# Will this change to a Trainium2 kernel pass its check?

The kernel runs 3 model parts in a row (fnetb, mingru, cerebras) on the 8 cores of one Trainium2 chip. It is written with Tile and Bass and kept as a source tree under src/, which a build step joins into one file. The check builds it, runs it in the instruction-level simulator with the race detector on, and compares the outputs with a reference. The source before the change passes.

## The change

~~~diff
--- a/src/cerebras/softmax.py
+++ b/src/cerebras/softmax.py
@@ -8,7 +8,7 @@
         env.put(weights=[env.arena.take("cerebras.weights", i) for i in range(2)], new_weights={}, inverse={})
     weights = env.get("weights")[head]
     peak, fresh, total = small("peak"), small("fresh"), small("total")
-    nc.vector.reduce_max(peak[:], scores[:], axis=env.axis_x)
+    env.marks.set("scores", nc.vector.reduce_max(peak[:], scores[:], axis=env.axis_x))
     nc.vector.tensor_scalar(peak[:], peak[:], new[:], -1.0, ALU.max, ALU.mult)
     fourfold = scores[:].rearrange("p (i j) -> p j i", j=4).unsqueeze(2).broadcast_to([P, 4, 4, 32])
     nc.scalar.activation(weights[:], fourfold, ACT.Exp, bias=peak[:], accum_out=total[:])
--- a/src/common/consts.py
+++ b/src/common/consts.py
@@ -74,8 +74,9 @@
         nc, arena = self.env.nc, self.env.arena
         short = arena.take("const.place_short", parts=1)
         nc.vector.tensor_copy(short[:], self.place_row[:])
-        ps = arena.bank("place", 0, [9])
-        nc.tensor.matmul(ps[:], self.ones[:], short[:], start=True, stop=True)
-        self.place = arena.take("const.place")
-        nc.vector.tensor_copy(self.place[:], ps[:])
+        self.place_sums = arena.bank("place", 0, [9])
+        nc.tensor.matmul(self.place_sums[:], self.ones[:], short[:], start=True, stop=True)
+    def keep_place(self):
+        self.place = self.env.arena.take("const.place")
+        self.env.nc.vector.tensor_copy(self.place[:], self.place_sums[:])
 
--- a/src/common/outputs.py
+++ b/src/common/outputs.py
@@ -1,16 +1,19 @@
 from concourse import mybir
 from src.common.env import BF16, CORES, P
 from src.common.exchange import cores
+from src.common.ordering import wait_for
 def make_box(env, index):
     box = env.nc.dram_tensor(f"box_{index}", [P, CORES, env.outs[index].shape[1]], BF16)
     env.put(**{f"box_{index}": box})
     return box[:, :, :]
-def store_tokens(env, index, y):
+def store_tokens(env, index, y, mark=None):
     nc, box = env.nc, env.get(f"box_{index}")
     rows = env.outs[index].rearrange("(r p) d -> p r d", p=P)
     for _, rank in cores(env.tc, mybir.EngineType.SP):
         if rank == 0:
-            nc.sync.dma_start(out=rows[:, 0, :], in_=y)
+            first = nc.sync.dma_start(out=rows[:, 0, :], in_=y)
+            if mark:
+                wait_for(env, first.ins, env.marks[mark], "the queues are kept free until then")
             nc.sync.dma_start(out=rows[:, 1:, :], in_=box[:, 1:, :])
 def store_columns(env, index, y, box):
     nc = env.nc
--- a/src/schedule.py
+++ b/src/schedule.py
@@ -69,12 +69,13 @@
     ("m.load", mingru_loads.load_up_and_down),
     ("c.load", values_in(5, 9)),
     ("f.norm_b", norm_b),
+    ("m.place", lambda env: env.consts.keep_place()),
     ("warm", warm(8, 1)),
     ("m.norm_a", mingru_norm_a),
     ("m.scans", scans_and_ends),
     ("m.side", side_branch),
     ("m.weigh", weigh_scans),
-    ("c.keys", keys_turned(2, "aaaaaa")),
+    ("c.keys", keys_turned(2, "aaaaaaaa")),
     ("c.bias", cerebras_loads.pick_biases),
     ("warm", warm(10, 1)),
     ("m.start", start_states),
@@ -84,7 +85,8 @@
     ("m.finish", finish_scans),
     ("m.out", out_proj),
     ("hold", hold("m.theirs")),
-    ("m.norm_m", lambda env: mingru_norm_m(env, keys_turned(8, "aaaa"))),
+    ("c.keys", keys_turned(10, "aa")),
+    ("m.norm_m", lambda env: mingru_norm_m(env, keys_turned(12, "aaaa"))),
     ("c.load", keys_in(8, 12)),
     ("c.load", values_in(0, 5)),
     ("c.load", values_in(9, 11)),
@@ -92,16 +94,14 @@
     ("c.clear", clear_spread),
     ("m.down", mingru_down),
     ("c.clear", cerebras_norms.clear_slots),
-    ("c.keys", keys_turned(12, "aaaaaa")),
+    ("c.keys", keys_turned(16, "aaaaa")),
     ("c.hand_over", hand_over),
-    ("c.keys", keys_turned(18, "dadada")),
+    ("c.keys", keys_turned(21, "dad")),
     ("warm", warm(24)),
     ("c.norm_a", cerebras_norms.norm_a),
     ("hold", hold("x")),
     ("c.load", values_in(11, 12)),
     ("c.load", cerebras_loads.load_out),
-    ("f.store", lambda env: store_tokens(env, 0, env.get("y0")[:])),
-    ("m.store", lambda env: store_tokens(env, 1, env.get("y1")[:])),
     ("c.load", cerebras_loads.load_up),
     ("c.query", query_and_key),
     ("c.query", spread_query),
@@ -110,6 +110,8 @@
     ("c.scores", lambda env: scores(env, 0)),
     ("c.scores", lambda env: scores(env, 1)),
     ("c.softmax", lambda env: softmax(env, 0)),
+    ("f.store", lambda env: store_tokens(env, 0, env.get("y0")[:], "scores")),
+    ("m.store", lambda env: store_tokens(env, 1, env.get("y1")[:])),
     ("c.value", value),
     ("c.softmax", lambda env: softmax(env, 1)),
     ("c.weights", lambda env: spread_weights(env, 0)),
~~~

## Review

The diff moves two stores, the first behind a mark, delays the place copy, and regroups the key turns. The question is which order of steps src/schedule.py holds before the change, and which steps stand between the moved ones.

~~~text
$ cat -n src/schedule.py | sed -n '1,80p'
1	from src.cerebras import loads as cerebras_loads
2	from src.cerebras import norms as cerebras_norms
3	from src.cerebras.down import down as cerebras_down
4	from src.cerebras.finish import finish as cerebras_finish
5	from src.cerebras.up import up as cerebras_up
6	from src.cerebras.cache import load_keys, load_values, turn_keys
7	from src.cerebras.hand_over import hand_over
8	from src.cerebras.mix import mix, weighted_sum
9	from src.cerebras.out_proj import out_proj as cerebras_out
10	from src.cerebras.qkv import query_and_key, value
11	from src.cerebras.scores import clear_spread, new_scores, scores, spread_query
12	from src.cerebras.softmax import softmax, spread_weights
13	from src.common.env import ACT
14	from src.common.outputs import store_columns, store_tokens
15	from src.common.tables import load_table, warm_up
16	from src.common.vectors import spread_columns
17	from src.fnetb import loads as fnetb_loads
18	from src.fnetb.down import down as fnetb_down
19	from src.fnetb.norm_a import norm_a as fnetb_norm_a
20	from src.fnetb.norm_b import norm_b
21	from src.fnetb.transform import mix_time, mix_width, turn_time
22	from src.fnetb.up import up as fnetb_up
23	from src.mingru import loads as mingru_loads
24	from src.mingru.chain import scans_and_ends, start_states
25	from src.mingru.down import down as mingru_down
26	from src.mingru.gate_up import gate_up
27	from src.mingru.norm_a import norm_a as mingru_norm_a
28	from src.mingru.norm_m import norm_m as mingru_norm_m
29	from src.mingru.out_proj import out_proj
30	from src.mingru.recurrence import finish_scans, side_branch, weigh_scans
31	def keys_in(first, last):
32	    return lambda env: load_keys(env, range(first, last))
33	def keys_turned(first, engines):
34	    return lambda env: turn_keys(env, range(first, first + len(engines)), engines)
35	def values_in(first, last):
36	    return lambda env: load_values(env, range(first, last))
37	def hold(mark):
38	    return lambda env: env.stream.hold(mark)
39	def table(function):
40	    return lambda env: load_table(env, function)
41	def warm(products, turn=0):
42	    return lambda env: warm_up(env, products, turn)
43	STAGES = (
44	    ("f.load", fnetb_loads.load_transform),
45	    ("short", lambda env: env.stream.shorten()),
46	    ("f.load", fnetb_loads.load_up),
47	    ("f.load", fnetb_loads.load_down),
48	    ("m.load", mingru_loads.load_gates),
49	    ("warm", warm(36)),
50	    ("f.turn", turn_time),
51	    ("f.mix_time", mix_time),
52	    ("f.mix_width", mix_width),
53	    ("c.load", keys_in(0, 2)),
54	    ("m.load", mingru_loads.load_side_and_out),
55	    ("c.load", keys_in(2, 4)),
56	    ("m.load", mingru_loads.load_gate),
57	    ("c.load", keys_in(4, 7)),
58	    ("f.columns", lambda env: spread_columns(env, 0)),
59	    ("f.columns", lambda env: spread_columns(env, 1)),
60	    ("f.norm_a", fnetb_norm_a),
61	    ("table", table(ACT.Gelu_apprx_tanh)),
62	    ("f.up", fnetb_up),
63	    ("f.down", fnetb_down),
64	    ("f.rows", fnetb_loads.spread_rows),
65	    ("m.place", lambda env: env.consts.spread_place()),
66	    ("table", table(ACT.Silu)),
67	    ("c.keys", keys_turned(0, "aa")),
68	    ("f.columns", lambda env: spread_columns(env, 2)),
69	    ("m.load", mingru_loads.load_up_and_down),
70	    ("c.load", values_in(5, 9)),
71	    ("f.norm_b", norm_b),
72	    ("warm", warm(8, 1)),
73	    ("m.norm_a", mingru_norm_a),
74	    ("m.scans", scans_and_ends),
75	    ("m.side", side_branch),
76	    ("m.weigh", weigh_scans),
77	    ("c.keys", keys_turned(2, "aaaaaa")),
78	    ("c.bias", cerebras_loads.pick_biases),
79	    ("warm", warm(10, 1)),
80	    ("m.start", start_states),
~~~

The question is which steps of src/schedule.py follow line 80, and where the stores stood among them.

~~~text
$ cat -n src/schedule.py | sed -n '81,150p'
81	    ("c.load", keys_in(7, 8)),
82	    ("c.load", cerebras_loads.load_q),
83	    ("c.load", cerebras_loads.load_kv),
84	    ("m.finish", finish_scans),
85	    ("m.out", out_proj),
86	    ("hold", hold("m.theirs")),
87	    ("m.norm_m", lambda env: mingru_norm_m(env, keys_turned(8, "aaaa"))),
88	    ("c.load", keys_in(8, 12)),
89	    ("c.load", values_in(0, 5)),
90	    ("c.load", values_in(9, 11)),
91	    ("m.gate_up", gate_up),
92	    ("c.clear", clear_spread),
93	    ("m.down", mingru_down),
94	    ("c.clear", cerebras_norms.clear_slots),
95	    ("c.keys", keys_turned(12, "aaaaaa")),
96	    ("c.hand_over", hand_over),
97	    ("c.keys", keys_turned(18, "dadada")),
98	    ("warm", warm(24)),
99	    ("c.norm_a", cerebras_norms.norm_a),
100	    ("hold", hold("x")),
101	    ("c.load", values_in(11, 12)),
102	    ("c.load", cerebras_loads.load_out),
103	    ("f.store", lambda env: store_tokens(env, 0, env.get("y0")[:])),
104	    ("m.store", lambda env: store_tokens(env, 1, env.get("y1")[:])),
105	    ("c.load", cerebras_loads.load_up),
106	    ("c.query", query_and_key),
107	    ("c.query", spread_query),
108	    ("c.new", new_scores),
109	    ("table", table(ACT.Exp)),
110	    ("c.scores", lambda env: scores(env, 0)),
111	    ("c.scores", lambda env: scores(env, 1)),
112	    ("c.softmax", lambda env: softmax(env, 0)),
113	    ("c.value", value),
114	    ("c.softmax", lambda env: softmax(env, 1)),
115	    ("c.weights", lambda env: spread_weights(env, 0)),
116	    ("c.weights", lambda env: spread_weights(env, 1)),
117	    ("table", table(ACT.Gelu_apprx_tanh)),
118	    ("c.mix", lambda env: weighted_sum(env, 0)),
119	    ("c.mix", lambda env: weighted_sum(env, 1)),
120	    ("c.mix", mix),
121	    ("c.bias", cerebras_loads.spread_bias_down),
122	    ("warm", warm(28)),
123	    ("c.out", cerebras_out),
124	    ("warm", warm(50)),
125	    ("c.norm_m", cerebras_norms.norm_m),
126	    ("hold", hold("x2")),
127	    ("c.load", cerebras_loads.load_down),
128	    ("c.up", cerebras_up),
129	    ("c.down", cerebras_down),
130	    ("warm", warm(16)),
131	    ("c.sum", cerebras_finish),
132	    ("c.store", lambda env: store_columns(env, 2, env.get("y2")[:], env.arena.take("cerebras.box"))),
133	)
134	def run(env):
135	    with env.tc.manual_schedule():
136	        for name, stage in STAGES:
137	            with env.nc.named_scope(name):
138	                stage(env)
~~~

The diff stores a bank named place for later reading. The question is which lines of src/ take a PSUM bank, and which ones name the place or the marks.

~~~text
$ grep -rnE '\.bank\(|place|\.marks|wait_for' src
src/schedule.py:65:    ("m.place", lambda env: env.consts.spread_place()),
src/common/halves.py:11:            ps = env.arena.bank("other", c)
src/common/halves.py:21:        env.marks.set(mark, nc.gpsimd.tensor_copy(spot[:], theirs[:, 0:1]))
src/common/halves.py:24:        ps = env.arena.bank("own", c)[:, :CHUNK]
src/common/arena.py:17:    "columns": (7, 2, 3), "rows": (0, 1), "heads": (6,), "place": (7,),
src/common/arena.py:36:        return f"{name.replace('.', '_')}_{self.serial}"
src/common/stream.py:2:from src.common.ordering import wait_for
src/common/stream.py:14:        self.holder = self.env.marks[mark]
src/common/stream.py:23:            wait_for(self.env, section, self.holder, "the stream is held")
src/common/tables.py:5:    ps = env.arena.bank("warm", turn, [192])
src/common/consts.py:11:    "place_row": ("const", 1024, [9], F32),
src/common/consts.py:17:    "place_short": ("const", 7552, [9], BF16),
src/common/consts.py:18:    "place": ("const", 7584, [9], F32),
src/common/consts.py:26:def place_table():
src/common/consts.py:45:        self.load_place()
src/common/consts.py:63:    def load_place(self):
src/common/consts.py:65:        table = env.nc.inline_tensor(place_table(), name="places")
src/common/consts.py:68:        self.place_row = env.arena.take("const.place_row", parts=1)
src/common/consts.py:69:        sem = env.tc.alloc_semaphore("place")
src/common/consts.py:70:        with env.tc.tile_critical(done={(sem, 32): [self.place_row[:], self.x_own[:]]}):
src/common/consts.py:72:            env.nc.scalar.dma_start(out=self.place_row[:], in_=table[bass.ds(number, 1), :]).then_inc(sem, 16)
src/common/consts.py:73:    def spread_place(self):
src/common/consts.py:75:        short = arena.take("const.place_short", parts=1)
src/common/consts.py:76:        nc.vector.tensor_copy(short[:], self.place_row[:])
src/common/consts.py:77:        ps = arena.bank("place", 0, [9])
src/common/consts.py:79:        self.place = arena.take("const.place")
src/common/consts.py:80:        nc.vector.tensor_copy(self.place[:], ps[:])
src/common/vectors.py:41:    sums = env.arena.bank("columns", part, [count(COLUMNS[first:last])])
src/common/vectors.py:56:    turned = env.arena.bank("heads", 0, [2, 3], dtype=BF16)
src/common/vectors.py:64:        ps = env.arena.bank(purpose, turn, [step])
src/common/turns.py:5:    turned = env.arena.bank(purpose, turn, [len(blocks), rows], BF16)
src/common/turns.py:12:    turned = [env.arena.bank("turn", i, [(blocks + 1) // 2, P], BF16) for i in range(2)]
src/common/env.py:14:        self.marks = Marks()
src/common/pipeline.py:13:    return [env.arena.bank(purpose, i, shape) for i in range(len(BANKS[purpose]))]
src/common/ordering.py:3:def wait_for(env, later, earlier, why):
src/fnetb/norm_b.py:10:    env.marks.set("f.sums", add_halves(env, own, theirs, total))
src/fnetb/transform.py:15:    sums = [env.arena.bank("mix", j, [2, 256]) for j in range(3)]
src/fnetb/transform.py:27:    outs = [env.arena.bank("width", c) for c in range(2)]
src/mingru/chain.py:18:    nc, take, place = env.nc, env.arena.take, env.consts.place
src/mingru/chain.py:28:    nc.vector.tensor_scalar(ends[:, 1, :], either[:, 0, :], place[:, EVEN : EVEN + 1], None, ALU.mult)
(66 lines in all)
~~~

Answered: src/mingru/chain.py reads consts.place from line 18 on, after the new copy. The schedule showed table, c.keys (line 67), f.columns (line 68), m.load, c.load and f.norm_b between the place matmul and the new copy. Hazards: bank 7 shared by columns and place; key banks and slots. The question is how src/common/arena.py hands out banks and SBUF bytes.

~~~text
$ cat -n src/common/arena.py | sed -n '1,80p'
1	from math import prod
2	from concourse import bass
3	from src.common.env import BF16, F32, P
4	ZONES = {
5	    "const": (0, 8192),
6	    "key": (8192, 49152),
7	    "val": (57344, 49152),
8	    "wa": (106496, 36864),
9	    "wb": (143360, 36864),
10	    "act": (180224, 30720),
11	    "zero": (210944, 384),
12	}
13	SIZE = {BF16: 2, F32: 4}
14	BANK_BYTES = 2048
15	BANKS = {
16	    "time": (0, 1), "mix": (2, 3, 4), "width": (5, 6),
17	    "columns": (7, 2, 3), "rows": (0, 1), "heads": (6,), "place": (7,),
18	    "turn": (0, 1), "keys": (6, 7, 0, 1),
19	    "up": (0, 1, 2, 3), "gate": (0, 1), "update": (2, 3),
20	    "other": (2, 3), "own": (4, 5),
21	    "query": (0, 1), "key": (4, 5), "new": (6, 7), "scores": (2, 3), "value": (0, 1), "weights": (4, 5),
22	    "attended": (0, 1), "mixed": (6, 7), "out": (0,), "down": (4, 5, 6), "sum": (0,), "bias": (7,), "warm": (7, 1),
23	}
24	class Arena:
25	    def __init__(self, tc, stack, plans):
26	        self.sbuf = stack.enter_context(tc.tile_pool(name="arena", bufs=1))
27	        self.psum = stack.enter_context(tc.tile_pool(name="banks", bufs=1, space=bass.MemoryType.PSUM))
28	        self.small_pool = stack.enter_context(tc.tile_pool(name="small", bufs=2))
29	        self.plan = {f"{layer}.{name}": spec for layer, plan in plans.items() for name, spec in plan.items()}
30	        for name, (zone, at, shape, dtype, *copies) in self.plan.items():
31	            need = prod(shape) * SIZE[dtype] * (copies[0] if copies else 1)
32	            assert at % 32 == 0 and at + need <= ZONES[zone][1], f"{name} does not fit in zone {zone}: {at} + {need}"
33	        self.serial = 0
34	    def label(self, name):
35	        self.serial += 1
36	        return f"{name.replace('.', '_')}_{self.serial}"
37	    def take(self, name, copy=0, parts=P):
38	        zone, at, shape, dtype, *copies = self.plan[name]
39	        assert copy < (copies[0] if copies else 1)
40	        offset = ZONES[zone][0] + at + copy * prod(shape) * SIZE[dtype]
41	        label = self.label(name)
42	        return self.sbuf.tile([parts, *shape], dtype, name=label, tag=label, offset=offset)
43	    def take_all(self, name):
44	        return [self.take(name, i) for i in range(self.plan[name][4])]
45	    def bank(self, purpose, turn=0, shape=(512,), dtype=F32, parts=P):
46	        assert prod(shape) * SIZE[dtype] <= BANK_BYTES
47	        label = self.label(f"ps_{purpose}")
48	        bank = BANKS[purpose][turn % len(BANKS[purpose])]
49	        return self.psum.tile([parts, *shape], dtype, name=label, tag=label, offset=bank * BANK_BYTES)
50	    def small(self, tag, shape, dtype=F32, parts=P):
51	        return self.small_pool.tile([parts, *shape], dtype, name=tag, tag=tag)
~~~

Answered: src/common/arena.py places place in bank 7, columns in 7, 2, 3, keys in 6, 7, 0, 1, and warm in 7, 1, each by turn. The question is how the loads and turns of src/cerebras/cache.py bound the groups, chunks and slots, so that the turn of each key block is known.

~~~text
$ cat -n src/cerebras/cache.py | sed -n '1,75p'
1	from concourse import bass
2	from src.common.env import ACT, P
3	from src.common.turns import turn_blocks
4	QUADS = 4
5	FULL = 8
6	KEY_CHUNKS = (8, 4)
7	RAW = [("raw_key", 0), ("raw_key", 1), ("raw_key", 2), ("raw_key", 3), ("raw_val", 0), ("raw_val", 1), ("raw_val", 2),
8	       ("raw_key", 0), ("raw_wa", 0), ("raw_wa", 1), ("raw_wa", 2), ("raw_wa", 3)]
9	def one_head(env, source, shared):
10	    parity = env.consts.parity(env.nc.sync)
11	    if shared:
12	        return source[bass.ds(parity * 64, 64), 1:2, :, :].rearrange("n o t e -> (n o) t e")
13	    return source[:, bass.ds(parity * 2, 1), :, :].rearrange("n o t e -> (n o) t e")
14	def load_values(env, chunks):
15	    n = 4 * QUADS
16	    for chunk in chunks:
17	        tile = env.arena.take("cerebras.values", chunk)
18	        env.live.setdefault("values", {})[chunk] = tile
19	        shared = chunk >= FULL
20	        first = n * (chunk - FULL * shared)
21	        head = one_head(env, env.ins["cerebras_v_past"], shared)[first : first + n]
22	        rows = head.rearrange("(g s) (i j) e -> s i g (j e)", s=4, j=4)
23	        env.stream.load(tile, [(tile[s * 32 : (s + 1) * 32].rearrange("p g j e -> p g (j e)"), rows[s]) for s in range(4)])
24	def load_keys(env, chunks):
25	    for chunk in chunks:
26	        name, slot = RAW[chunk]
27	        tile = env.arena.take(f"cerebras.{name}", slot)
28	        env.live.setdefault("raw_keys", {})[chunk] = tile
29	        shared = chunk >= KEY_CHUNKS[0]
30	        head = one_head(env, env.ins["cerebras_k_past"], shared)
31	        if shared:
32	            first = 16 * (chunk - KEY_CHUNKS[0])
33	            pieces = [(tile[h * 64 : (h + 1) * 64], head[:, h * 64 + first : h * 64 + first + 16, :]) for h in range(2)]
34	        else:
35	            pieces = [(tile[:], head[:, 16 * chunk : 16 * (chunk + 1), :])]
36	        env.stream.load(tile, pieces)
37	def turn_keys(env, groups, engines):
38	    keys, raw = env.live.setdefault("keys", {}), env.get("raw_keys")
39	    for group, engine in zip(groups, engines, strict=True):
40	        chunk, half = divmod(group, 2)
41	        head = int(chunk >= KEY_CHUNKS[0])
42	        if head not in keys:
43	            keys[head] = env.arena.take(("cerebras.keys_full", "cerebras.keys_shared")[head])
44	        turned = turn_blocks(env, "keys", group, [raw[chunk][:, 8 * half + t, :] for t in range(8)])
45	        first = 8 * (group - 2 * KEY_CHUNKS[0] * head)
46	        if head:
47	            out = keys[1][:].rearrange("p n (h t) -> p h n t", h=2)[:, :, :, first : first + 8]
48	            source = turned[:].rearrange("p t (h n) -> p h n t", h=2)
49	        else:
50	            out, source = keys[0][:, :, first : first + 8], turned[:].rearrange("p t n -> p n t")
51	        env.nc.vector.tensor_copy(out, source) if engine == "d" else env.nc.scalar.activation(out, source, ACT.Copy)
~~~

Answered: turn_keys in src/cerebras/cache.py passes the group number itself as the bank turn, so group 1 lies in bank 7 between the place matmul and the new copy. The question here is what engine and tile the turn_blocks function of src/common/turns.py uses for the product into the keys bank.

~~~text
$ cat -n src/common/turns.py | sed -n '1,40p'
1	from src.common.env import ACT, ALU, BF16, P
2	from src.common.products import every
3	def turn_blocks(env, purpose, turn, blocks):
4	    rows = blocks[0].shape[0]
5	    turned = env.arena.bank(purpose, turn, [len(blocks), rows], BF16)
6	    for i, block in enumerate(blocks):
7	        env.nc.tensor.transpose(turned[:, i, :], block, env.consts.ident[:rows, :rows])
8	    return turned
9	def turn_out(env, row, outs, gain, bias=None):
10	    nc, column = env.nc, env.consts.column
11	    blocks = len(outs)
12	    turned = [env.arena.bank("turn", i, [(blocks + 1) // 2, P], BF16) for i in range(2)]
13	    for m, out in enumerate(outs):
14	        source = turned[m % 2][:, m // 2, :]
15	        nc.tensor.transpose(source, row[:, every(blocks, m)], env.consts.ident[:])
16	        scale, shift = column(gain, m), column(bias, m) if bias else None
17	        if m % 2:
18	            nc.scalar.activation(out, source, ACT.Identity, bias=shift if bias else 0.0, scale=scale)
19	        elif bias:
20	            nc.vector.tensor_scalar(out, source, scale, shift, ALU.mult, ALU.add)
21	        else:
22	            nc.vector.tensor_scalar(out, source, scale, None, ALU.mult)
~~~

Answered: turn_blocks in src/common/turns.py transposes on nc.tensor into a keys bank, group 1 lying in bank 7. The docs may state how Tile orders two tiles over the same bytes. The question is which lines of docs name an explicit offset, a release, or an old tile that is read after a new one is placed over it.

~~~text
$ grep -rnE 'offset=|[Rr]eleas|overlap|deadlock|add_manual_dep' docs
(library or docs, not printed)
~~~

Answered: the docs grep points to lines 48 to 54 of docs/trainium-docs/programming-models/02-tile.md on tile offsets. The question is what that page says of reading an earlier overlapped tile after a later one was written.

~~~text
$ cat -n docs/trainium-docs/programming-models/02-tile.md | sed -n '44,100p'
(library or docs, not printed)
~~~

Answered: the page says that a tile's first write waits for the last use of tiles written earlier on its bytes, so group 1 in bank 7 waits for keep_place. The question is which engines spread_columns uses in src/common/vectors.py.

~~~text
$ cat -n src/common/vectors.py | sed -n '1,72p'
1	from types import SimpleNamespace
2	from src.common.env import ACT, BF16, P
3	from src.common.products import every
4	COLUMNS = (
5	    ("fnetb_g_a0", 6), ("fnetb_b_a0", 6), ("fnetb_b_m0up", 12),
6	    ("mingru_g_a", 6), ("mingru_b_u", 6), ("mingru_b_f", 6), ("mingru_g_m", 6),
7	    ("cerebras_g_a", 12), ("cerebras_b_a", 12),
8	    ("cerebras_g_m", 12), ("cerebras_b_m", 12), ("cerebras_b_up", 6),
9	)
10	ROWS = (
11	    ("fnetb_b_m0down", 768), ("mingru_b_o", 768), ("cerebras_b_o", 192), ("cerebras_b_v", 384), ("cerebras_b_down", 192),
12	)
13	HEADS = ("cerebras_b_q", "cerebras_b_k")
14	EARLY_ROWS = (("fnetb_g_b0", 768), ("fnetb_b_b0", 768))
15	CUTS = (0, 3, 7, len(COLUMNS))
16	def count(columns):
17	    return sum(n for _, n in columns)
18	def load_vectors(env, engine):
19	    ins, take = env.ins, env.arena.take
20	    where, loads, tiles = {}, [], []
21	    wide = [(name, n * P) for name, n in COLUMNS]
22	    parts = [(f"const.column_rows_{i}", wide[CUTS[i] : CUTS[i + 1]]) for i in range(3)]
23	    for tile, names in (("const.early_rows", EARLY_ROWS), *parts, ("const.rows", ROWS)):
24	        tile = take(tile, parts=1)
25	        tiles.append(tile)
26	        at = 0
27	        for name, n in names:
28	            loads.append((tile[:, at : at + n], ins[name].rearrange("(o n) -> o n", o=1)))
29	            where[name] = (tile, at, n)
30	            at += n
31	    heads = take("const.heads", parts=6)
32	    loads += [(heads[3 * i : 3 * i + 3, :], ins[name].rearrange("(h e) -> h e", e=P)) for i, name in enumerate(HEADS)]
33	    sem = env.tc.alloc_semaphore("vectors")
34	    with env.tc.tile_critical(done={(sem, 16 * len(loads)): [tile[:] for tile in (*tiles, heads)]}):
35	        for out, in_ in loads:
36	            engine.dma_start(out=out, in_=in_).then_inc(sem, 16)
37	    return SimpleNamespace(where=where, heads=heads, waiting=[])
38	def spread_columns(env, part):
39	    v = env.consts.vectors
40	    first, last = CUTS[part : part + 2]
41	    sums = env.arena.bank("columns", part, [count(COLUMNS[first:last])])
42	    tile = env.arena.take(f"const.columns_{part}")
43	    v.waiting.append((tile, sums))
44	    at = 0
45	    for name, n in COLUMNS[first:last]:
46	        row, begin, size = v.where[name]
47	        for k in range(n):
48	            env.nc.tensor.matmul(sums[:, at + k : at + k + 1], row[:, begin:][:, every(n, k, 0, size)], env.consts.ones[:, :1],
49	                                 start=True, stop=True)
50	        v.where[name] = (tile, at, n)
51	        at += n
52	def keep_columns(env):
53	    tile, sums = env.consts.vectors.waiting.pop(0)
54	    env.nc.vector.tensor_copy(tile[:], sums[:])
55	def turn_heads(env):
56	    turned = env.arena.bank("heads", 0, [2, 3], dtype=BF16)
57	    env.nc.tensor.transpose(turned[:].rearrange("p v h -> p (v h)"), env.consts.vectors.heads[:], env.consts.ident[:6, :6])
58	    return turned
59	def spread_row(env, name, out, purpose, turn=0):
60	    nc = env.nc
61	    n = out.shape[1]
62	    step = 384 if n % 384 == 0 else n
63	    for first in range(0, n, step):
64	        ps = env.arena.bank(purpose, turn, [step])
65	        nc.tensor.matmul(ps[:], env.consts.ones[:], env.consts.row(name, first, step), start=True, stop=True)
66	        nc.scalar.activation(out[:, first : first + step], ps[:], ACT.Copy)
~~~

Answered: spread_columns runs matmuls on nc.tensor, and keep_columns holds the vector copy apart from it. The norm_b stage stands at line 71 of src/schedule.py, before the new copy. The question is which vector instructions src/fnetb/norm_b.py issues, and whether one reads the product of a later tensor instruction.

~~~text
$ cat -n src/fnetb/norm_b.py | sed -n '1,40p'
1	from src.common.env import ALU
2	from src.common.halves import add_halves
3	from src.common.norms import mean_and_rstd
4	from src.common.vectors import keep_columns
5	from src.fnetb.config import CHUNK, EPS
6	def norm_b(env):
7	    nc = env.nc
8	    (own, theirs), gain, bias = env.get("fnetb_sums", "fnetb_gain", "fnetb_bias")
9	    total, y = env.arena.take("fnetb.sum"), env.arena.take("fnetb.y")
10	    env.marks.set("f.sums", add_halves(env, own, theirs, total))
11	    moments, rstd = mean_and_rstd(env, [total[:, c * CHUNK : (c + 1) * CHUNK] for c in range(2)], EPS)
12	    nc.vector.scalar_tensor_tensor(total[:], total[:], moments[:, 0:1], gain[:], ALU.subtract, ALU.mult)
13	    nc.vector.scalar_tensor_tensor(y[:], total[:], rstd[:], bias[:], ALU.mult, ALU.add)
14	    keep_columns(env)
15	    env.put(y0=y)
~~~

Answered: keep_columns at line 14 of src/fnetb/norm_b.py copies on nc.vector before keep_place; its columns were likely those of part 2. The question is how many waiting entries src/fnetb/norm_a.py takes at line 13.

~~~text
$ cat -n src/fnetb/norm_a.py | sed -n '1,25p'
1	from src.common.env import P
2	from src.common.halves import OTHER, OWN
3	from src.common.norms import center, mean_and_rstd
4	from src.common.turns import turn_out
5	from src.common.vectors import keep_columns
6	from src.fnetb.config import BLOCKS, CHUNK, EPS
7	def norm_a(env):
8	    x, x1, normed = env.get("mixed_x"), env.arena.take_all("fnetb.x1"), env.arena.take("fnetb.normed")
9	    with env.exchange.open(x1[OTHER][:]) as port:
10	        moments, rstd = mean_and_rstd(env, x, EPS)
11	        center(env, [normed[:, c * CHUNK : (c + 1) * CHUNK] for c in range(2)], x, moments, rstd)
12	        for _ in range(2):
13	            keep_columns(env)
14	        outs = [x1[OWN][:, m * P : (m + 1) * P] for m in range(BLOCKS)]
15	        turn_out(env, normed[:], outs, "fnetb_g_a0", "fnetb_b_a0")
16	        port.go(port.swap(x1[OWN][:]))
17	        port.receive(16)
18	    env.put(x1=x1)
~~~

Answered: norm_a takes two entries, so norm_b at line 14 takes part 2, written behind group 1 on the tensor engine. The cycle needs each engine to keep the order in which its instructions are written under manual_schedule, opened at line 135 of src/schedule.py. The question is which lines of docs describe manual_schedule and the order it leaves on an engine.

~~~text
$ grep -rnE manual_schedule docs
(library or docs, not printed)
~~~

Answered: the docs showed per-engine written order and added waits. The bank 7 cycle is closed by read lines; the question is how the changed kernel's check comes out.

## Verdict

1. The change delays the vector copy of the place bank to after f.norm_b, regroups key turns, and holds the first store for a softmax reduction.
2. arena.py lines 17 and 18 put place in bank 7 and keys in 6, 7, 0, 1; cache.py line 44 passes the group as turn. Group 1 (schedule.py line 67) therefore lies on place's bank.
3. Before, consts.py line 80 copied place at once, ahead of group 1. Now the last read is keep_place, after norm_b. The Tile page makes the first write of group 1 wait for that read.
4. schedule.py line 135 uses manual_schedule: each engine keeps the written order. On the tensor engine, the part 2 column matmuls (line 68; vectors.py line 48) stand behind group 1.
5. norm_a.py lines 12 and 13 take parts 0 and 1, so norm_b.py line 14 copies part 2 on vector, ahead of keep_place. That copy waits for those matmuls, they stand behind group 1, group 1 waits for keep_place, and keep_place stands behind that copy: a cycle.
6. Lesser risks: chain.py reads consts.place from line 18 on, after the new copy. Raw key chunks 4 to 7 are turned after schedule.py lines 57 and 81 load them. The manual dependency of the first store remains open.
7. The cycle weighs most: the build likely refuses it.

Forecast: deadlock.

## The check

~~~text
tile_stack_fnetb_mingru_cerebras.py: 50 modules, 1559 lines
E   concourse.bass_interp.DeadlockException: Deadlock detected!
E   Tile mingru_w_up_89_1234 (needed by I-5245, InstRemoteWaitInc from src/common/stream.py:18) is waiting for a slot of tag 'mingru_w_up_89' (without tag= or offset=, a tile's tag is its name) of pool 'arena' (bufs=1); live tiles on the bytes of that tag's free slots: const_column_rows_2_10_132.
E   Tile ps_keys_86_1166 (needed by I-1167, InstMatmult from src/common/turns.py:7) is waiting for a slot of tag 'ps_keys_86' (without tag= or offset=, a tile's tag is its name) of pool 'banks' (bufs=1); live tiles on the bytes of that tag's free slots: ps_place_83_1149.
E   If tiles on the same bytes must be live at the same time, give one of them other bytes, for example with offset= or a larger ring window.
Core 0 deadlocked waiting for tile slot mingru_w_up_89_1234 (space=SB, bytes=786432, tag=Some("mingru_w_up_89_arena_95")) in I-5245
Core 0 deadlocked waiting for tile slot ps_keys_86_1166 (space=PSUM, bytes=262144, tag=Some("ps_keys_86_banks_98")) in I-1167
(cores stuck: [0]; every core's waits and its program are in check.log)
1 failed
~~~

## Finding the cause

The build refused the cycle: ps_keys_86 waits for the bytes of ps_place_83, and mingru_w_up waits for column_rows_2. The question is what fnetb's down stage uses when the place matmul follows, so that another bank can be given to place.

~~~text
$ cat -n src/fnetb/down.py | sed -n '1,40p'
1	from src.common.halves import OWN, half_sums
2	from src.common.products import accumulate, add_rows, add_to, every
3	from src.common.env import P
4	from src.fnetb.config import BLOCKS, CHUNK, HIDDEN_BLOCKS
5	def down(env):
6	    x1, hidden, w_down = env.get("x1", "hidden", "fnetb_w_down")
7	    def part(out, slot, cols):
8	        accumulate(env, out, [(hidden[slot][:, f, :], w_down[f][:, cols]) for f in range(HIDDEN_BLOCKS)])
9	    def rest(out, cols):
10	        parts = slice(cols.start // BLOCKS, cols.stop // BLOCKS)
11	        for k in range(BLOCKS):
12	            add_to(env, out[:, every(BLOCKS, k)], x1[OWN][parts, k * P : (k + 1) * P], env.consts.ident[parts, parts])
13	        add_rows(env, out, env.consts.row("fnetb_b_m0down", cols.start, CHUNK))
14	    env.put(fnetb_sums=half_sums(env, "fnetb.mine", "fnetb.theirs", part, rest))
~~~

The check output says that every core's waits and its program are in check.log. The question is which lines of check.log name the waits of the stuck engines and the instructions of the cycle.

~~~text
$ grep -rnE 'consts\.py|vectors\.py|ps_place|ps_keys_86|column_rows_2|stream\.py:18|turns\.py:7' check.log
2:Core 0, ins I-1168, InstMatmult from src/common/turns.py:7 deadlocked waiting for instruction I-1167, InstMatmult from src/common/turns.py:7 to start in instruction I-1168
3:Core 0, ins I-1169, InstMatmult from src/common/turns.py:7 deadlocked waiting for instruction I-1168, InstMatmult from src/common/turns.py:7 to start in instruction I-1169
4:Core 0, ins I-1169, InstMatmult from src/common/turns.py:7 deadlocked waiting for instruction I-1167, InstMatmult from src/common/turns.py:7 to start in instruction I-1169
5:Core 0, ins I-1170, InstMatmult from src/common/turns.py:7 deadlocked waiting for instruction I-1169, InstMatmult from src/common/turns.py:7 to start in instruction I-1170
6:Core 0, ins I-1170, InstMatmult from src/common/turns.py:7 deadlocked waiting for instruction I-1167, InstMatmult from src/common/turns.py:7 to start in instruction I-1170
7:Core 0, ins I-1170, InstMatmult from src/common/turns.py:7 deadlocked waiting for instruction I-1168, InstMatmult from src/common/turns.py:7 to start in instruction I-1170
8:Core 0, ins I-1171, InstMatmult from src/common/turns.py:7 deadlocked waiting for instruction I-1168, InstMatmult from src/common/turns.py:7 to start in instruction I-1171
9:Core 0, ins I-1171, InstMatmult from src/common/turns.py:7 deadlocked waiting for instruction I-1170, InstMatmult from src/common/turns.py:7 to start in instruction I-1171
10:Core 0, ins I-1171, InstMatmult from src/common/turns.py:7 deadlocked waiting for instruction I-1167, InstMatmult from src/common/turns.py:7 to start in instruction I-1171
11:Core 0, ins I-1171, InstMatmult from src/common/turns.py:7 deadlocked waiting for instruction I-1169, InstMatmult from src/common/turns.py:7 to start in instruction I-1171
12:Core 0, ins I-1172, InstMatmult from src/common/turns.py:7 deadlocked waiting for instruction I-1168, InstMatmult from src/common/turns.py:7 to start in instruction I-1172
13:Core 0, ins I-1172, InstMatmult from src/common/turns.py:7 deadlocked waiting for instruction I-1170, InstMatmult from src/common/turns.py:7 to start in instruction I-1172
14:Core 0, ins I-1172, InstMatmult from src/common/turns.py:7 deadlocked waiting for instruction I-1167, InstMatmult from src/common/turns.py:7 to start in instruction I-1172
15:Core 0, ins I-1172, InstMatmult from src/common/turns.py:7 deadlocked waiting for instruction I-1171, InstMatmult from src/common/turns.py:7 to start in instruction I-1172
16:Core 0, ins I-1172, InstMatmult from src/common/turns.py:7 deadlocked waiting for instruction I-1169, InstMatmult from src/common/turns.py:7 to start in instruction I-1172
17:Core 0, ins I-1173, InstMatmult from src/common/turns.py:7 deadlocked waiting for instruction I-1168, InstMatmult from src/common/turns.py:7 to start in instruction I-1173
18:Core 0, ins I-1173, InstMatmult from src/common/turns.py:7 deadlocked waiting for instruction I-1172, InstMatmult from src/common/turns.py:7 to start in instruction I-1173
[cut]
~~~

The changed schedule gives mingru's norm_m key groups 12 to 15 and turns groups 10 and 11 ahead of it. The question is where src/mingru/norm_m.py calls the turn.

~~~text
$ cat -n src/mingru/norm_m.py | sed -n '1,40p'
1	from src.common.env import P
2	from src.common.halves import OTHER, OWN
3	from src.common.norms import rms_columns
4	from src.common.outputs import make_box
5	from src.mingru.config import BLOCKS, EPS
6	def norm_m(env, meanwhile):
7	    h, normed = env.arena.take_all("mingru.h_m"), env.arena.take("mingru.normed_m")
8	    with env.exchange.open(h[OTHER][:], make_box(env, 0)) as port:
9	        outs = [h[OWN][:, m * P : (m + 1) * P] for m in range(BLOCKS)]
10	        rms_columns(env, env.get("mingru_x1")[:], normed[:], outs, "mingru_g_m", EPS, meanwhile)
11	        port.go(port.swap(h[OWN][:]), port.to_box(env.get("y0")[:]))
12	        port.receive(16)
13	    env.put(mingru_h_m=h)
~~~

The marked store adds a manual dependency inside a core switch, a point left open so far. The question is which lines of lib/concourse/tile_rust.pyi describe add_manual_dep.

~~~text
$ grep -rnE manual_dep lib/concourse/tile_rust.pyi
(library or docs, not printed)
~~~

Answered: check.log shows the column matmuls behind I-1167; fnetb down uses half_sums, whose bank 2 product vector copies ahead of place; norm_m passes the turns to rms_columns; the stub grep listed add_manual_dep at line 675, which was not read. The question is whether bank 2 for place ends the cycle.

The build names ps_keys_86, needed by I-1167 of src/common/turns.py line 7, waiting for the bytes of the live ps_place_83. Both lie in bank 7 by src/common/arena.py lines 17 and 18. The change put keep_place after f.norm_b, so key group 1 waits for that later vector copy. The column matmuls of part 2 (src/common/vectors.py line 48, I-1179 in check.log) stand behind I-1167 on the tensor engine. Under manual_schedule, keep_columns in src/fnetb/norm_b.py line 14 stands ahead of keep_place on vector and waits for these matmuls. This closes the cycle. The wait of mingru_w_up for const_column_rows_2, whose readers are the same matmuls, likely follows from it.

~~~diff
--- a/src/common/arena.py
+++ b/src/common/arena.py
@@ -14,7 +14,7 @@
 BANK_BYTES = 2048
 BANKS = {
     "time": (0, 1), "mix": (2, 3, 4), "width": (5, 6),
-    "columns": (7, 2, 3), "rows": (0, 1), "heads": (6,), "place": (7,),
+    "columns": (7, 2, 3), "rows": (0, 1), "heads": (6,), "place": (2,),
     "turn": (0, 1), "keys": (6, 7, 0, 1),
     "up": (0, 1, 2, 3), "gate": (0, 1), "update": (2, 3),
     "other": (2, 3), "own": (4, 5),
~~~

The build likely orders the kernel, since place in bank 2 meets neither keys 6 and 7, columns 3, nor own 4 and 5 before keep_place. The run likely passes; the manual dependency inside the core switch remains the least certain point.

~~~text
tile_stack_fnetb_mingru_cerebras.py: 50 modules, 1559 lines
Relative error of output 0 in the simulator: 3.581e-03
Relative error of output 1 in the simulator: 6.006e-03
Relative error of output 2 in the simulator: 7.166e-03
1 passed
~~~

## Why

src/common/arena.py put the PSUM tiles of place and key group 1 both in bank 7. The change moved the copy of place to keep_place, after f.norm_b, so the transposes of group 1 (src/common/turns.py line 7) waited for that copy. The part 2 column matmuls stood behind them on the tensor engine, and norm_b's keep_columns, ahead of keep_place on vector, waited for those matmuls. Tile's scheduler refused the build, naming ps_keys_86 and ps_place_83. Moving place alone to bank 2 made the check pass, which bears out the shared bank; no run isolates the leg through keep_columns. With both in bank 7, the build held when the copy of place was written ahead of group 1 and failed when it was written after norm_b's keep_columns; with place in bank 2, that later copy held.

Read before the verdict: src/schedule.py:1-80, src/schedule.py:81-150, src/common/arena.py:1-80, src/cerebras/cache.py:1-75, src/common/turns.py:1-40, docs/trainium-docs/programming-models/02-tile.md:44-100, src/common/vectors.py:1-72, src/fnetb/norm_b.py:1-40, src/fnetb/norm_a.py:1-25.
